# Will this change to a Trainium2 kernel pass its check?

The kernel runs 3 model parts in a row (fastc, vitl, phimoe) on the 8 cores of one Trainium2 chip. It is written with Tile and Bass and kept as a source tree under src/, which a build step joins into one file. The check builds it, runs it in the instruction-level simulator with the race detector on, and compares the outputs with a reference. The source before the change passes.

## The change

~~~diff
--- a/src/common/arena.py
+++ b/src/common/arena.py
@@ -15,6 +15,9 @@
         for n in self.shape[1:]:
             cells *= n
         return -(-cells * width_of(self.dtype) // 32) * 32
+def weight_bufs(w, first, last, dtype):
+    each = lambda s, i: s if isinstance(s, str) else s[i]
+    return [Buf(f"{w.name}{i}", w.shape(), dtype, each(first, i), each(last, i)) for i in range(w.pieces)]
 def layout(bufs, stages):
     at = {s: i for i, s in enumerate(stages)}
     placed, where = [], {}
--- a/src/common/context.py
+++ b/src/common/context.py
@@ -1,10 +1,11 @@
 from src.common.arena import Arena
 from src.common.flags import Flags
+from src.common.stream import Stream
 class Ctx:
     def __init__(self, tc, ins, outs, stack, bufs, stages):
         self.tc, self.nc, self.ins, self.outs = tc, tc.nc, ins, outs
         self.arena = Arena(tc, stack, bufs, stages)
-        self.flags = Flags(tc)
+        self.flags, self.stream = Flags(tc), Stream(tc)
         self.columns = {}
     def src(self, name):
         t = self.ins[name]
--- a/src/common/params.py
+++ b/src/common/params.py
@@ -7,16 +7,17 @@
         Buf(f"{group}_rows", [P, P], BF16, load, turned),
         Buf(f"{group}_cols", [P, rows], F32, load, last),
     ]
-def load(k, group, vectors, sources, engine):
+def load(k, group, vectors, sources, engine=None):
     rows = k.tile(f"{group}_rows")
     k.nc.vector.memset(rows[:], 0.0)
-    first = 0
+    first, copies = 0, []
     for name, count in vectors:
         for row, col, src in sources[name]:
             n, w = src.shape
-            engine.dma_start(rows[first + row : first + row + n, col : col + w], src)
+            copies.append((rows[first + row : first + row + n, col : col + w], src))
         k.columns[name] = (k.tile(f"{group}_cols"), first)
         first += count
+    k.stream.load([rows], copies, engine)
 def turn(k, group, bank):
     cols = k.tile(f"{group}_cols")
     n = cols.shape[1]
--- a/src/common/project.py
+++ b/src/common/project.py
@@ -1,7 +1,9 @@
 def held_weights(k, out, w, x, m0, m1):
-    chunks = w.shape[1]
+    tile = hasattr(w, "shape") and not callable(w.shape)
+    chunks = w.shape[1] if tile else w.chunks
     for c in range(chunks):
-        k.nc.tensor.matmul(out, lhsT=w[:, c, m0:m1], rhs=x(c), start=c == 0, stop=c == chunks - 1)
+        lhs = w[:, c, m0:m1] if tile else w.at(k, c, m0, m1)
+        k.nc.tensor.matmul(out, lhsT=lhs, rhs=x(c), start=c == 0, stop=c == chunks - 1)
 def held_rows(k, out, x, w, chunks):
     for c in range(chunks):
         k.nc.tensor.matmul(out, lhsT=x(c), rhs=w(c), start=c == 0, stop=c == chunks - 1)
--- /dev/null
+++ b/src/common/stream.py
@@ -0,0 +1,41 @@
+from concourse import mybir
+from src.common.types import P
+LANES = 12
+SYNC = mybir.DependencyInfo(mybir.DependencyClass.Sync, mybir.DependencyReason.DATA)
+class Stream:
+    def __init__(self, tc):
+        self.tc, self.nc, self.turn, self.after = tc, tc.nc, 0, None
+        self.lanes = [tc.alloc_semaphore(f"stream{i}") for i in range(LANES)]
+    def gate(self, inst):
+        self.after = inst
+    def load(self, tiles, copies, engine=None):
+        engine = engine or self.nc.sync
+        lane = self.lanes[self.turn % LANES]
+        self.turn += 1
+        done = {}
+        with self.tc.tile_critical(name=f"load_{tiles[0].tensor.name if hasattr(tiles[0], 'tensor') else self.turn}", done=done) as section:
+            for dst, src in copies:
+                engine.dma_start(dst, src).then_inc(lane, 16)
+            done[(lane, 16 * len(copies))] = [t[:] for t in tiles]
+        if self.after is not None:
+            self.tc.add_manual_dep(section, self.after.ins.name, SYNC, reason="stream gate")
+class Weight:
+    def __init__(self, name, source, rows, cols, axis="cols", pieces=1, part=P):
+        self.name, self.source, self.axis, self.pieces, self.part = name, source, axis, pieces, part
+        self.chunks, self.cols = rows // part, cols
+        self.step = (cols if axis == "cols" else self.chunks) // pieces
+    def shape(self):
+        return [self.part, self.chunks, self.step] if self.axis == "cols" else [self.part, self.step, self.cols]
+    def load(self, k, which=None):
+        src = k.src(self.source).rearrange("(c p) n -> p c n", p=self.part)
+        for i in range(self.pieces) if which is None else which:
+            at = slice(i * self.step, (i + 1) * self.step)
+            tile = k.tile(f"{self.name}{i}")
+            k.stream.load([tile], [(tile[:], src[:, :, at] if self.axis == "cols" else src[:, at, :])])
+    def at(self, k, chunk, lo, hi):
+        if self.axis == "cols":
+            i = lo // self.step
+            return k.tile(f"{self.name}{i}")[:, chunk, lo - i * self.step : hi - i * self.step]
+        i = chunk // self.step
+        return k.tile(f"{self.name}{i}")[:, chunk - i * self.step, lo:hi]
+
--- a/src/fastc/config.py
+++ b/src/fastc/config.py
@@ -1,3 +1,4 @@
+from src.common.stream import Weight
 D, HID, HEADS, HEAD = 512, 2048, 8, 64
 CH = D // 128
 TOKENS, A, B, HALO, TAPS = 1280, 32, 128, 4, 9
@@ -10,8 +11,15 @@
 HALF = WIN // 2
 EPS = 1e-5
 SCALE = 0.125
-FFN1 = dict(tag="f1", gain="g_f1", bias="b_f1", up="f1up", b_up="b_f1up", down="f1down", b_down="b_f1down", n=WIN)
-FFN2 = dict(tag="f2", gain="g_f2", bias="b_f2", up="f2up", b_up="b_f2up", down="f2down", n=OUT)
+W_F1UP = Weight("w_f1up", "fastc_w_f1up", D, HID, "cols", 4)
+W_F1DOWN = Weight("w_f1down", "fastc_w_f1down", HID, D, "rows", 4)
+W_O = Weight("w_o", "fastc_w_o", D, D, part=HEAD)
+W_PW1 = Weight("w_pw1", "fastc_w_pw1", D, 2 * D)
+W_PW2 = Weight("w_pw2", "fastc_w_pw2", D, D)
+W_F2UP = Weight("w_f2up", "fastc_w_f2up", D, HID, "cols", 4)
+W_F2DOWN = Weight("w_f2down", "fastc_w_f2down", HID, D, "rows", 4)
+FFN1 = dict(tag="f1", gain="g_f1", bias="b_f1", up=W_F1UP, b_up="b_f1up", down=W_F1DOWN, b_down="b_f1down", n=WIN)
+FFN2 = dict(tag="f2", gain="g_f2", bias="b_f2", up=W_F2UP, b_up="b_f2up", down=W_F2DOWN, n=OUT)
 EARLY = [("g_f1", 4), ("b_f1", 4), ("b_f1up", 16), ("b_f1down", 4), ("g_a", 4), ("b_a", 4), ("b_qk", 1), ("b_o", 4), ("g_c", 4), ("b_c", 4), ("b_pw1", 8)]
 LATE = [("taps", 36), ("g_dw", 4), ("b_dw", 4), ("b_pw2", 4), ("g_f2", 4), ("b_f2", 4), ("b_f2up", 16)]
 ALL8 = ("core_a", "core_b", "hbm")
--- a/src/fastc/conv.py
+++ b/src/fastc/conv.py
@@ -9,21 +9,22 @@
     flags[0, 0] = flags[7, 1] = 0.0
     table = k.nc.inline_tensor(flags, name="edge_flags")
     pid = k.nc.sync.partition_id()
-    k.nc.sync.dma_start(k.tile("edge")[:], table[bass.ds(pid, 1), :].rearrange("o e -> (o e)").partition_broadcast(128))
+    row = table[bass.ds(pid, 1), :].rearrange("o e -> (o e)").partition_broadcast(128)
+    k.stream.load([k.tile("edge")], [(k.tile("edge")[:], row)])
 def diagonals(k):
     diag, eye = k.tile("tap_diag"), k.tile("eye")
     for i in range(c.TAPS * c.CH):
         k.nc.gpsimd.tensor_scalar(diag[:, i, :], eye[:], k.col("taps", i), 0.5, OP.mult, OP.mult)
 def gated(k, x, bank, ring):
-    nc, h, w, glu = k.nc, k.tile("h_c"), k.tile("w_pw1"), k.tile("glu")
+    nc, h, glu = k.nc, k.tile("h_c"), k.tile("glu")
     cen, rstd = norm.feature_norm(k, "c", x, c.EPS, bank, k.tile("mean512"))
     norm.apply_features(k, cen, rstd[:], h, "g_c", "b_c")
     n, half, gate = c.WIN, k.tile("half_b"), k.tile("gate")
     for m in range(c.CH):
         ps = ring.next()
         a, g = ps[:, 0:n], ps[:, n : 2 * n]
-        held_weights(k, g, w, lambda j: h[:, j, :], c.D + m * 128, c.D + m * 128 + 128)
-        held_weights(k, a, w, lambda j: h[:, j, :], m * 128, m * 128 + 128)
+        held_weights(k, g, c.W_PW1, lambda j: h[:, j, :], c.D + m * 128, c.D + m * 128 + 128)
+        held_weights(k, a, c.W_PW1, lambda j: h[:, j, :], m * 128, m * 128 + 128)
         nc.vector.tensor_scalar(half[:, m : m + 1], k.col("b_pw1", c.CH + m), 0.5, None, OP.mult)
         nc.scalar.activation(gate[:], g, ACT.Tanh, scale=0.5, bias=half[:, m : m + 1])
         nc.vector.tensor_scalar(gate[:], gate[:], 1.0, None, OP.add)
@@ -39,13 +40,13 @@
             nc.tensor.matmul(ps[:, 0 : c.OUT], lhsT=diag[:, j * c.CH + m, :], rhs=glu[:, m, j : j + c.OUT], start=j == 0, stop=j == c.TAPS - 1)
         nc.scalar.copy(conv[:, m, :], ps[:, 0 : c.OUT])
 def project(k, x, out, bank, ring):
-    nc, act, w, conv = k.nc, k.tile("act"), k.tile("w_pw2"), k.tile("conv")
+    nc, act, conv = k.nc, k.tile("act"), k.tile("conv")
     cen, rstd = norm.feature_norm(k, "dw", conv, c.EPS, bank, k.tile("mean512"))
     for m in range(c.CH):
         nc.vector.tensor_tensor(conv[:, m, :], cen[:, m, :], rstd[:], OP.mult)
         nc.scalar.activation(act[:, m, :], conv[:, m, :], ACT.Silu, scale=k.col("g_dw", m), bias=k.col("b_dw", m))
     for m in range(c.CH):
         ps = ring.next()
-        held_weights(k, ps[:, 0 : c.OUT], w, lambda j: act[:, j, :], m * 128, m * 128 + 128)
+        held_weights(k, ps[:, 0 : c.OUT], c.W_PW2, lambda j: act[:, j, :], m * 128, m * 128 + 128)
         nc.vector.scalar_tensor_tensor(out[:, m, :], ps[:, 0 : c.OUT], k.col("b_pw2", m), x[:, m, c.HALO : c.HALO + c.OUT], OP.add, OP.add)
 
--- a/src/fastc/ffn.py
+++ b/src/fastc/ffn.py
@@ -4,7 +4,7 @@
 from src.fastc import config as c
 def hidden(k, x, f, bank, ring, per_bank):
     nc, n, tag = k.nc, f["n"], f["tag"]
-    h, hid, w = k.tile(f"h_{tag}"), k.tile(f"hid_{tag}"), k.tile(f"w_{f['up']}")
+    h, hid = k.tile(f"h_{tag}"), k.tile(f"hid_{tag}")
     cen, rstd = norm.feature_norm(k, tag, x, c.EPS, bank, k.tile("mean512"))
     norm.apply_features(k, cen, rstd[:], h, f["gain"], f["bias"])
     for m in range(0, c.HID // 128, per_bank):
@@ -12,22 +12,21 @@
         group = range(m, min(m + per_bank, c.HID // 128))
         for i in group:
             at = (i - m) * n
-            held_weights(k, ps[:, at : at + n], w, lambda j: h[:, j, :], i * 128, i * 128 + 128)
+            held_weights(k, ps[:, at : at + n], f["up"], lambda j: h[:, j, :], i * 128, i * 128 + 128)
         for i in group:
             at = (i - m) * n
             nc.scalar.activation(hid[:, i, :], ps[:, at : at + n], ACT.Silu, bias=k.col(f["b_up"], i))
     return hid
 def down(k, x, out, f, hid, banks):
-    nc, n, w = k.nc, f["n"], k.tile(f"w_{f['down']}")
+    nc, n = k.nc, f["n"]
     half, xh = k.tile("half_b"), k.tile("xh")
-    first = k.col(f["b_down"])
     for m in range(c.CH):
         nc.vector.tensor_scalar(half[:, m : m + 1], k.col(f["b_down"], m), 0.5, None, OP.mult)
         nc.gpsimd.tensor_scalar(xh[:, m, :], x[:, m, :], half[:, m : m + 1], None, OP.add)
     ps = [banks.next() for _ in range(c.CH)]
     for j in range(c.HID // 128):
         for m in range(c.CH):
-            nc.tensor.matmul(ps[m][:, 0:n], lhsT=w[:, j, m * 128 : m * 128 + 128], rhs=hid[:, j, :], start=j == 0, stop=j == 15)
+            nc.tensor.matmul(ps[m][:, 0:n], lhsT=f["down"].at(k, j, m * 128, m * 128 + 128), rhs=hid[:, j, :], start=j == 0, stop=j == 15)
     for m in range(c.CH):
         nc.vector.scalar_tensor_tensor(out[:, m, :], ps[m][:, 0:n], 0.5, xh[:, m, :], OP.mult, OP.add)
 
--- a/src/fastc/leave.py
+++ b/src/fastc/leave.py
@@ -4,7 +4,7 @@
 from src.fastc import config as c
 PARTS = (("b", c.B0, c.B), ("a", 0, c.A))
 def finish(k, x, hid, rings):
-    nc, w = k.nc, k.tile("w_f2down")
+    nc = k.nc
     for part, at, n in PARTS:
         res, y0 = k.tile(f"res_{part}"), k.tile(f"y0_{part}")
         turned = rings.next()
@@ -12,7 +12,7 @@
             nc.tensor.transpose(turned[0:n, m * 128 : m * 128 + 128], x[:, m, at : at + n], k.tile("eye32")[:])
         nc.vector.scalar_tensor_tensor(res[:], k.tile("b_row")[0:n, :], 0.5, turned[0:n, :], OP.mult, OP.add)
         ps = rings.next()
-        held_rows(k, ps[0:n, :], lambda j: hid[:, j, at : at + n], lambda j: w[:, j, :], 16)
+        held_rows(k, ps[0:n, :], lambda j: hid[:, j, at : at + n], lambda j: c.W_F2DOWN.at(k, j, 0, c.D), 16)
         nc.vector.scalar_tensor_tensor(res[:], ps[0:n, :], 0.5, res[:], OP.mult, OP.add)
         stats = norm.row_stats(k, f"r{part}", res[:], c.EPS)
         norm.row_apply(k, res[:], res[:], stats)
--- a/src/fastc/load.py
+++ b/src/fastc/load.py
@@ -2,23 +2,22 @@
 from src.common import params
 from src.common.types import BF16
 from src.fastc import config as c
-def weight(k, name, src):
-    tile = k.tile(name)
-    k.nc.sync.dma_start(tile[:], src.rearrange("(c p) n -> p c n", p=tile.shape[0]))
 def window(k):
     nc, x, tok = k.nc, k.src("fastc_x"), k.tile("x_tok")
     pid = nc.sync.partition_id()
     b = c.FIRST_B - c.HALO
     low = nc.s_assert_within(pid * c.A - ((pid + 7) // 8) * c.HALO, 0, c.TOKENS - c.HALO)
     high = nc.s_assert_within(pid * c.B + (c.FIRST_B + c.B) - (pid // 7) * c.HALO, 0, c.TOKENS - c.HALO)
-    for p, n, j, start in (
-        (4, 36, 0, pid * c.A),
-        (40, 48, 0, pid * c.B + b),
-        (0, 84, 1, pid * c.B + (b + 48)),
-        (0, 4, 0, low),
-        (84, 4, 1, high),
-    ):
-        nc.sync.dma_start(tok[p : p + n, j, :], x[bass.ds(start, n), :])
+    k.stream.load([tok], [
+        (tok[p : p + n, j, :], x[bass.ds(start, n), :])
+        for p, n, j, start in (
+            (4, 36, 0, pid * c.A),
+            (40, 48, 0, pid * c.B + b),
+            (0, 84, 1, pid * c.B + (b + 48)),
+            (0, 4, 0, low),
+            (84, 4, 1, high),
+        )
+    ])
 def vectors(k):
     get = lambda n: [(0, 0, params.whole(k.src(f"fastc_{n}")))]
     row = lambda n, col: (0, col, k.src(f"fastc_{n}").rearrange("(o p) -> o p", o=1))
@@ -27,15 +26,15 @@
         params.load(k, group, names, {n: special[n] if n in special else get(n) for n, _ in names}, k.nc.scalar)
 def rows(k):
     for tile, name in (("bv_row", "b_v"), ("b_row", "b_f2down"), ("g_out", "g_out"), ("b_out", "b_out")):
-        k.nc.scalar.dma_start(k.tile(tile)[:], k.src(f"fastc_{name}").partition_broadcast(128))
+        k.stream.load([k.tile(tile)], [(k.tile(tile)[:], k.src(f"fastc_{name}").partition_broadcast(128))], k.nc.scalar)
 def weights(k):
-    for name in ("f1up", "f1down", "qkv", "o", "pw1", "pw2", "f2up", "f2down"):
-        if name == "qkv":
-            for i, part in enumerate("qkv"):
-                src = k.src(f"fastc_w_{part}").rearrange("(c p) n -> p c n", p=128)
-                k.nc.sync.dma_start(k.tile("w_qkv")[:, :, i * 64 : i * 64 + 64], src)
-        else:
-            weight(k, f"w_{name}", k.src(f"fastc_w_{name}"))
+    c.W_F1UP.load(k)
+    c.W_F1DOWN.load(k)
+    w = k.tile("w_qkv")
+    parts = [(w[:, :, i * 64 : i * 64 + 64], k.src(f"fastc_w_{n}").rearrange("(c p) n -> p c n", p=128)) for i, n in enumerate("qkv")]
+    k.stream.load([w], parts)
+    for weight in (c.W_O, c.W_PW1, c.W_PW2, c.W_F2UP, c.W_F2DOWN):
+        weight.load(k)
 def turn_window(k, ring):
     nc, tok, x0 = k.nc, k.tile("x_tok"), k.tile("x0")
     n = c.HALF
--- a/src/fastc/mix.py
+++ b/src/fastc/mix.py
@@ -11,9 +11,9 @@
         nc.vector.tensor_copy(win[:, :, at + n : at + n + h], cut(first + n)[:, :, 0:h])
     exchange.turn_over(k, got[:], win[:], "R p S t -> S p R t", got[:])
 def project(k, x, out, ring):
-    nc, got, w = k.nc, k.tile("mix_got"), k.tile("w_o")
+    nc, got = k.nc, k.tile("mix_got")
     for m in range(c.CH):
         ps = ring.next()
-        held_weights(k, ps[:, 0 : c.WIN], w, lambda r: got[:, r, :], m * 128, m * 128 + 128)
+        held_weights(k, ps[:, 0 : c.WIN], c.W_O, lambda r: got[:, r, :], m * 128, m * 128 + 128)
         nc.vector.scalar_tensor_tensor(out[:, m, :], ps[:, 0 : c.WIN], k.col("b_o", m), x[:, m, :], OP.add, OP.add)
 
--- a/src/fastc/plan.py
+++ b/src/fastc/plan.py
@@ -1,5 +1,5 @@
 from src.common import attention, norm, params
-from src.common.arena import Buf
+from src.common.arena import Buf, weight_bufs
 from src.common.types import BF16, F32, P
 from src.fastc import config as c
 def bufs():
@@ -47,15 +47,10 @@
         Buf("res_a", [c.A, c.D], F32, "leave", "leave"),
         Buf("y0_b", [P, c.D], BF16, "leave", "v_mix"),
         Buf("y0_a", [c.A, c.D], BF16, "leave", "leave"),
-        Buf("w_f1up", [P, c.CH, c.HID], BF16, "start", "f1"),
-        Buf("w_f1down", [P, 16, c.D], BF16, "start", "f1"),
         Buf("w_qkv", [P, c.CH, 192], BF16, "start", "qkv"),
-        Buf("w_o", [c.HEAD, 8, c.D], BF16, "start", "mix"),
-        Buf("w_pw1", [P, c.CH, 2 * c.D], BF16, "start", "conv"),
-        Buf("w_pw2", [P, c.CH, c.D], BF16, "start", "conv"),
-        Buf("w_f2up", [P, c.CH, c.HID], BF16, "start", "f2"),
-        Buf("w_f2down", [P, 16, c.D], BF16, "start", "leave"),
     ]
+    for w, last in ((c.W_F1UP, "f1"), (c.W_F1DOWN, "f1"), (c.W_O, "mix"), (c.W_PW1, "conv"), (c.W_PW2, "conv"), (c.W_F2UP, "f2"), (c.W_F2DOWN, "leave")):
+        out += weight_bufs(w, "start", last, BF16)
     out += params.plan("early", c.EARLY, "start", "start", "conv") + params.plan("late", c.LATE, "start", "qkv", "f2")
     for tag, n, first, last in (("f1", c.WIN, "f1", "f1"), ("a", c.WIN, "qkv", "qkv"), ("c", c.WIN, "conv", "conv"), ("dw", c.OUT, "conv", "conv"), ("f2", c.OUT, "f2", "f2")):
         out += norm.plan(tag, c.CH, n, first, last)
--- a/src/fastc/rope.py
+++ b/src/fastc/rope.py
@@ -1,9 +1,9 @@
 from src.common.types import BF16, OP
 from src.fastc import config as c
 def load(k):
-    for i, name in enumerate(("cos", "sin")):
-        src = k.src(f"fastc_{name}").rearrange("(b p) d -> p b d", p=128)
-        k.nc.scalar.dma_start(k.tile("cos_n")[:, i, :, :], src)
+    nat = k.tile("cos_n")
+    copies = [(nat[:, i, :, :], k.src(f"fastc_{n}").rearrange("(b p) d -> p b d", p=128)) for i, n in enumerate(("cos", "sin"))]
+    k.stream.load([nat], copies, k.nc.scalar)
 def make(k, ring):
     nc, nat, rep, table = k.nc, k.tile("cos_n"), k.tile("cos_r"), k.tile("cos_t")
     for g in range(4):
--- a/src/phimoe/config.py
+++ b/src/phimoe/config.py
@@ -1,3 +1,4 @@
+from src.common.stream import Weight
 D, HALF, HEAD, GROUPS, PAST = 2048, 1024, 128, 4, 256
 CH, IN = D // 128, HALF // 128
 SEQS, OWN, FIRST = 32, 16, 992
@@ -16,4 +17,8 @@
     "phimoe_v_past": ("hbm", HEADS, None, None),
 }
 VECTORS = [("p_g_a", 16), ("p_b_a", 16), ("p_cos", 1), ("p_sin", 1)]
+W_Q = Weight("pw_q", "phimoe_w_q", D, 512)
+W_K = Weight("pw_k", "phimoe_w_k", D, HEAD)
+W_V = Weight("pw_v", "phimoe_w_v", D, HEAD)
+W_O = Weight("pw_o", "phimoe_w_o", 512, D)
 
--- a/src/phimoe/leave.py
+++ b/src/phimoe/leave.py
@@ -2,11 +2,11 @@
 from src.common.types import F32, OP
 from src.phimoe import config as c
 def project(k, ring):
-    nc, mix, w, part = k.nc, k.tile("p_mix"), k.tile("pw_o"), k.tile("p_part")
+    nc, mix, part = k.nc, k.tile("p_mix"), k.tile("p_part")
     for at in range(0, c.D, 512):
         ps = ring.next()
         for g in range(c.GROUPS):
-            nc.tensor.matmul(ps[0 : c.OWN, :], lhsT=mix[:, g, :], rhs=w[:, g, at : at + 512], start=g == 0, stop=g == c.GROUPS - 1)
+            nc.tensor.matmul(ps[0 : c.OWN, :], lhsT=mix[:, g, :], rhs=c.W_O.at(k, g, at, at + 512), start=g == 0, stop=g == c.GROUPS - 1)
         nc.vector.tensor_copy(part[:, at : at + 512], ps[0 : c.OWN, :])
 def finish(k, all1):
     nc, got, x, y = k.nc, k.tile("p_all"), k.tile("p_xf"), k.tile("y2")
--- a/src/phimoe/load.py
+++ b/src/phimoe/load.py
@@ -1,15 +1,14 @@
 from src.common import params
-from src.fastc.load import weight
 from src.phimoe import config as c
-def early(k):
-    q = k.nc.sync
+def run(k):
     for tile, name in (("p_kn", "k_past"), ("p_v", "v_past")):
-        q.dma_start(k.tile(tile)[:], k.src(f"phimoe_{name}").rearrange("b o (p two) d -> p b (o two) d", two=2))
+        src = k.src(f"phimoe_{name}").rearrange("b o (p two) d -> p b (o two) d", two=2)
+        k.stream.load([k.tile(tile)], [(k.tile(tile)[:], src)])
     row = lambda n: k.src(f"phimoe_{n}")
     sources = {"p_g_a": [(0, 0, params.whole(row("g_a")))], "p_b_a": [(0, 0, params.whole(row("b_a")))]}
     for n in ("cos", "sin"):
         sources[f"p_{n}"] = [(0, 0, row(n)), (0, 64, row(n))]
-    params.load(k, "phimoe", c.VECTORS, sources, q)
-    for n in "qkvo":
-        weight(k, f"pw_{n}", k.src(f"phimoe_w_{n}"))
+    params.load(k, "phimoe", c.VECTORS, sources)
+    for weight in (c.W_Q, c.W_K, c.W_V, c.W_O):
+        weight.load(k)
 
--- a/src/phimoe/plan.py
+++ b/src/phimoe/plan.py
@@ -1,16 +1,12 @@
 from src.common import norm, params
-from src.common.arena import Buf
+from src.common.arena import Buf, weight_bufs
 from src.common.types import BF16, F32, P
 from src.phimoe import config as c
 def bufs():
     out = [
-        Buf("pw_q", [P, c.CH, 512], BF16, "v_down", "p_in"),
-        Buf("pw_k", [P, c.CH, c.HEAD], BF16, "v_down", "p_in"),
-        Buf("pw_v", [P, c.CH, c.HEAD], BF16, "v_down", "p_in"),
-        Buf("pw_o", [P, c.GROUPS, c.D], BF16, "v_down", "p_out"),
-        Buf("p_kn", [P, c.OWN, 2, c.HEAD], BF16, "v_down", "v_leave"),
+        Buf("p_kn", [P, c.OWN, 2, c.HEAD], BF16, "v_up", "v_leave"),
         Buf("p_kt", [P, c.OWN, c.PAST], BF16, "v_leave", "p_attn"),
-        Buf("p_v", [P, c.OWN, 2, c.HEAD], BF16, "v_down", "p_attn"),
+        Buf("p_v", [P, c.OWN, 2, c.HEAD], BF16, "v_up", "p_attn"),
         Buf("p_turn", [P, P], BF16, "v_leave", "p_in"),
         Buf("p_swap", [P, P], BF16, "v_leave", "v_leave"),
         Buf("p_mask", [c.ROWS, c.OWN], F32, "v_leave", "p_attn"),
@@ -32,5 +28,7 @@
         Buf("p_xf", [c.SEQS, c.HALF], BF16, "p_out", "p_out"),
         Buf("y2", [c.SEQS, c.D], BF16, "p_out", "p_out"),
     ]
-    return out + params.plan("phimoe", c.VECTORS, "v_down", "v_leave", "p_in") + norm.row_plan("pn", "p_in", "p_in")
+    for w, last in ((c.W_Q, "p_in"), (c.W_K, "p_in"), (c.W_V, "p_in"), (c.W_O, "p_out")):
+        out += weight_bufs(w, "v_up", last, BF16)
+    return out + params.plan("phimoe", c.VECTORS, "v_up", "v_leave", "p_in") + norm.row_plan("pn", "p_in", "p_in")
 
--- a/src/phimoe/qkv.py
+++ b/src/phimoe/qkv.py
@@ -21,9 +21,9 @@
     n = c.OWN
     ps = ring.next()
     for g in range(c.GROUPS + 1):
-        w, at = (k.tile("pw_q"), g * 128) if g < c.GROUPS else (k.tile("pw_k"), 0)
+        w, at = (c.W_Q, g * 128) if g < c.GROUPS else (c.W_K, 0)
         for j in range(c.CH):
-            nc.tensor.matmul(ps[:, g * n : g * n + n], lhsT=w[:, j, at : at + 128], rhs=h[:, j, :], start=j == 0, stop=j == c.CH - 1)
+            nc.tensor.matmul(ps[:, g * n : g * n + n], lhsT=w.at(k, j, at, at + 128), rhs=h[:, j, :], start=j == 0, stop=j == c.CH - 1)
     nc.vector.tensor_copy(qk[:], ps[:, 0 : qk.shape[1]])
     turned = ring.next()
     nc.tensor.matmul(turned[:, 0 : qk.shape[1]], lhsT=k.tile("p_turn")[:], rhs=qk[:], start=True, stop=True)
@@ -32,6 +32,6 @@
     nc.vector.tensor_copy(k.tile("p_k")[:], turned[:, c.ROWS : c.ROWS + n])
     ps = ring.next()
     for j in range(c.CH):
-        nc.tensor.matmul(ps[0:n, 0:128], lhsT=h[:, j, :], rhs=k.tile("pw_v")[:, j, :], start=j == 0, stop=j == c.CH - 1)
+        nc.tensor.matmul(ps[0:n, 0:128], lhsT=h[:, j, :], rhs=c.W_V.at(k, j, 0, 128), start=j == 0, stop=j == c.CH - 1)
     nc.vector.tensor_copy(k.tile("p_vn")[:], ps[0:n, 0:128])
 
--- a/src/schedule.py
+++ b/src/schedule.py
@@ -57,14 +57,14 @@
     f_conv.diagonals(k)
     f_qkv.project(k, low)
     ar.enter("attn")
+    v_load.first(k)
     f_attend.run(k)
     ar.enter("mix")
-    v_load.early(k)
     f_mix.send(k)
     f_mix.project(k, k.tile("x1"), k.tile("x2"), low)
     ar.enter("conv")
     f_conv.gated(k, k.tile("x2"), high, low)
-    v_load.out_weight(k)
+    v_load.second(k)
     f_conv.taps(k, low)
     f_conv.project(k, k.tile("x2"), k.tile("x3"), high, low)
     ar.enter("f2")
@@ -79,20 +79,20 @@
     turn(k, "vitl", low)
     v_fold.run(k, high)
     ar.enter("v_in")
-    v_load.mlp(k)
     v_qkv.spread(k, low)
     v_mix.residual(k)
     v_qkv.project(k, low)
     ar.enter("v_attn")
+    v_load.third(k)
     v_attend.run(k)
     ar.enter("v_mix")
     v_mix.send(k)
     v_mix.project(k, low)
     v_mix.normed(k, high)
     ar.enter("v_up")
+    p_load.run(k)
     v_mlp.up(k, low)
     ar.enter("v_down")
-    p_load.early(k)
     v_mlp.down(k, wide)
     ar.enter("v_leave")
     return v_leave.gather(k)
--- a/src/vitl/config.py
+++ b/src/vitl/config.py
@@ -1,3 +1,4 @@
+from src.common.stream import Weight
 D, HALF, HID, HEAD = 1024, 512, 4096, 64
 CH, IN = D // 128, HALF // 128
 TOKENS, OWN = 1024, 128
@@ -7,4 +8,7 @@
 ALL8 = ("core_a", "core_b", "hbm")
 SHARDS = {f"vitl_w_{n}": (None, ALL8) for n in "qkv"} | {f"vitl_b_{n}": (ALL8,) for n in "qkv"}
 VECTORS = [("v_g_a", 8), ("v_b_a", 8), ("v_b_q", 1), ("v_b_k", 1), ("v_g_m", 8), ("v_b_m", 8), ("v_b_up", 32)]
+W_O = Weight("vw_o", "vitl_w_o", D, D, "rows", 2)
+W_UP = Weight("vw_up", "vitl_w_up", D, HID, "cols", 8)
+W_DOWN = Weight("vw_down", "vitl_w_down", HID, D, "rows", 8)
 
--- a/src/vitl/load.py
+++ b/src/vitl/load.py
@@ -1,18 +1,17 @@
 from src.common import params
-from src.fastc.load import weight
 from src.vitl import config as c
-def early(k):
-    for i, part in enumerate("qkv"):
-        src = k.src(f"vitl_w_{part}").rearrange("(c p) n -> p c n", p=128)
-        k.nc.sync.dma_start(k.tile("vw_raw")[:, :, i * 128 : i * 128 + 128], src)
-    sources = {n: [(0, 0, params.whole(k.src("vitl_" + n[2:])))] for n, _ in c.VECTORS}
-    params.load(k, "vitl", c.VECTORS, sources, k.nc.sync)
-    k.nc.sync.dma_start(k.tile("vb_row")[:], k.src("vitl_b_v").partition_broadcast(128))
-def out_weight(k):
-    weight(k, "vw_o", k.src("vitl_w_o"))
-def mlp(k):
-    for tile, name in (("vo_row", "b_o"), ("vd_row", "b_down")):
-        k.nc.sync.dma_start(k.tile(tile)[:], k.src(f"vitl_{name}").partition_broadcast(128))
-    weight(k, "vw_up", k.src("vitl_w_up"))
-    weight(k, "vw_down", k.src("vitl_w_down"))
+def first(k):
+    raw = k.tile("vw_raw")
+    parts = [(raw[:, :, i * 128 : i * 128 + 128], k.src(f"vitl_w_{n}").rearrange("(c p) n -> p c n", p=128)) for i, n in enumerate("qkv")]
+    k.stream.load([raw], parts)
+    params.load(k, "vitl", c.VECTORS, {n: [(0, 0, params.whole(k.src("vitl_" + n[2:])))] for n, _ in c.VECTORS})
+    for tile, name in (("vb_row", "b_v"), ("vo_row", "b_o"), ("vd_row", "b_down")):
+        k.stream.load([k.tile(tile)], [(k.tile(tile)[:], k.src(f"vitl_{name}").partition_broadcast(128))])
+    c.W_O.load(k)
+    c.W_UP.load(k, range(3))
+def second(k):
+    c.W_UP.load(k, range(3, 8))
+    c.W_DOWN.load(k, range(3))
+def third(k):
+    c.W_DOWN.load(k, range(3, 8))
 
--- a/src/vitl/mix.py
+++ b/src/vitl/mix.py
@@ -11,11 +11,11 @@
         at = slice(i * c.HALF, i * c.HALF + c.HALF)
         k.nc.gpsimd.tensor_tensor(res[:, at], k.tile("vo_row")[:, at], y0[:], OP.add)
 def project(k, ring):
-    nc, got, w, res = k.nc, k.tile("v_got"), k.tile("vw_o"), k.tile("v_res")
+    nc, got, res = k.nc, k.tile("v_got"), k.tile("v_res")
     for half in range(2):
         at = slice(half * 512, half * 512 + 512)
         ps = ring.next()
-        held_rows(k, ps[:], lambda j: got[:, j, :], lambda j: w[:, j, at], 8)
+        held_rows(k, ps[:], lambda j: got[:, j, :], lambda j: c.W_O.at(k, j, at.start, at.stop), 8)
         nc.vector.tensor_tensor(res[:, at], ps[:], res[:, at], OP.add)
 def normed(k, ring):
     nc, res, hn, h = k.nc, k.tile("v_res"), k.tile("v_hn"), k.tile("v_h")
--- a/src/vitl/mlp.py
+++ b/src/vitl/mlp.py
@@ -2,22 +2,22 @@
 from src.common.types import ACT, OP
 from src.vitl import config as c
 def up(k, ring):
-    nc, h, hid, w, bias = k.nc, k.tile("v_h"), k.tile("v_hid"), k.tile("vw_up"), k.tile("v_bup")
+    nc, h, hid, bias = k.nc, k.tile("v_h"), k.tile("v_hid"), k.tile("v_bup")
     cols, first = k.columns["v_b_up"]
     nc.vector.tensor_scalar(bias[:], cols[:, first : first + 32], c.GATE, None, OP.mult)
     for m in range(0, 32, 4):
         ps = ring.next()
         for i in range(4):
-            held_weights(k, ps[:, i * 128 : i * 128 + 128], w, lambda j: h[:, j, :], (m + i) * 128, (m + i) * 128 + 128)
+            held_weights(k, ps[:, i * 128 : i * 128 + 128], c.W_UP, lambda j: h[:, j, :], (m + i) * 128, (m + i) * 128 + 128)
         for i in range(4):
             nc.scalar.activation(hid[:, m + i, :], ps[:, i * 128 : i * 128 + 128], ACT.Silu, bias=bias[:, m + i : m + i + 1], scale=c.GATE)
 def down(k, ring):
-    nc, hid, w, res, y1 = k.nc, k.tile("v_hid"), k.tile("vw_down"), k.tile("v_res"), k.tile("y1")
+    nc, hid, res, y1 = k.nc, k.tile("v_hid"), k.tile("v_res"), k.tile("y1")
     ps = [ring.next(), ring.next()]
     for j in range(32):
         for half in range(2):
             at = slice(half * 512, half * 512 + 512)
-            nc.tensor.matmul(ps[half][:], lhsT=hid[:, j, :], rhs=w[:, j, at], start=j == 0, stop=j == 31)
+            nc.tensor.matmul(ps[half][:], lhsT=hid[:, j, :], rhs=c.W_DOWN.at(k, j, at.start, at.stop), start=j == 0, stop=j == 31)
     for half in range(2):
         at = slice(half * 512, half * 512 + 512)
         nc.vector.scalar_tensor_tensor(y1[:, at], ps[half][:], 1.0 / c.GATE, res[:, at], OP.mult, OP.add)
--- a/src/vitl/plan.py
+++ b/src/vitl/plan.py
@@ -1,16 +1,16 @@
 from src.common import attention, norm, params
-from src.common.arena import Buf
+from src.common.arena import Buf, weight_bufs
 from src.common.types import BF16, F32, P
 from src.vitl import config as c
 def bufs():
     out = [
-        Buf("vw_raw", [P, c.CH, 384], BF16, "mix", "v_fold"),
+        Buf("vw_raw", [P, c.CH, 384], BF16, "attn", "v_fold"),
         Buf("vw_half", [P, 384], F32, "v_fold", "v_fold"),
         Buf("vw_qkv", [P, c.IN, 384], BF16, "v_fold", "v_in"),
         Buf("vb_col", [P, c.CH], BF16, "v_fold", "v_fold"),
         Buf("vb_wide", [P, c.CH, P], BF16, "v_fold", "v_fold"),
         Buf("vb_qk", [P, 2], F32, "v_fold", "v_in"),
-        Buf("vb_row", [P, P], BF16, "mix", "v_fold"),
+        Buf("vb_row", [P, P], BF16, "attn", "v_fold"),
         Buf("vb_v", [P, P], F32, "v_fold", "v_in"),
         Buf("vx_n", [P, c.HALF], BF16, "v_in", "v_in"),
         Buf("vx_own", [P, c.IN, c.OWN], BF16, "v_in", "v_in"),
@@ -19,21 +19,21 @@
         Buf("v_mix", [P, c.TOKENS], BF16, "v_attn", "v_mix"),
         Buf("v_got", [P, 8, c.OWN], BF16, "v_attn", "v_mix"),
         Buf("v_res", [P, c.D], F32, "v_in", "v_down"),
-        Buf("vo_row", [P, c.D], BF16, "v_in", "v_mix"),
-        Buf("vd_row", [P, c.D], BF16, "v_in", "v_mix"),
+        Buf("vo_row", [P, c.D], BF16, "attn", "v_mix"),
+        Buf("vd_row", [P, c.D], BF16, "attn", "v_mix"),
         Buf("v_hn", [P, c.D], BF16, "v_mix", "v_mix"),
         Buf("v_h", [P, c.CH, c.OWN], BF16, "v_mix", "v_up"),
         Buf("v_bup", [P, 32], F32, "v_up", "v_up"),
         Buf("v_hid", [P, 32, c.OWN], BF16, "v_up", "v_down"),
         Buf("y1", [P, c.D], BF16, "v_down", "v_leave"),
-        Buf("vw_o", [P, 8, c.D], BF16, "conv", "v_mix"),
-        Buf("vw_up", [P, c.CH, c.HID], BF16, "v_in", "v_up"),
-        Buf("vw_down", [P, 32, c.D], BF16, "v_in", "v_down"),
     ]
     out += attention.plan("va", 2, 2 * c.TOKENS // 256, c.TOKENS, "v_attn", "v_attn")
     for h in range(2):
         out += [Buf(f"v_q{h}", [c.HEAD + 1, c.TOKENS], BF16, "v_in", "v_attn"), Buf(f"v_k{h}", [c.HEAD + 1, c.TOKENS], BF16, "v_in", "v_attn")]
-    out += params.plan("vitl", c.VECTORS, "mix", "v_fold", "v_up")
+    out += weight_bufs(c.W_O, "attn", "v_mix", BF16)
+    out += weight_bufs(c.W_UP, ["attn"] * 3 + ["conv"] * 5, "v_up", BF16)
+    out += weight_bufs(c.W_DOWN, ["conv"] * 3 + ["v_attn"] * 5, "v_down", BF16)
+    out += params.plan("vitl", c.VECTORS, "attn", "v_fold", "v_up")
     out += norm.row_plan("v0", "v_in", "v_in") + norm.row_plan("v1", "v_mix", "v_mix")
     return out
 
~~~

## Review

The change moves weight loads into critical sections with twelve shared semaphore lanes and splits some of the weights into pieces. How does the arena place buffers, and what does it do when a stage is entered?

~~~text
$ cat -n src/common/arena.py | sed -n '1,63p'
1	from typing import NamedTuple
2	from src.common.types import F32, P, PSUM, width_of
3	SBUF_BYTES = 206 * 1024
4	BANK_BYTES = 2048
5	BANKS = 8
6	class Buf(NamedTuple):
7	    name: str
8	    shape: list
9	    dtype: object
10	    first: str
11	    last: str
12	    @property
13	    def nbytes(self):
14	        cells = 1
15	        for n in self.shape[1:]:
16	            cells *= n
17	        return -(-cells * width_of(self.dtype) // 32) * 32
18	def layout(bufs, stages):
19	    at = {s: i for i, s in enumerate(stages)}
20	    placed, where = [], {}
21	    order = sorted(bufs, key=lambda b: -b.nbytes * (1 + at[b.last] - at[b.first]))
22	    for b in order:
23	        lo, hi = at[b.first], at[b.last]
24	        assert lo <= hi, b
25	        busy = sorted((o, o + n) for o, n, f, l in placed if f <= hi and lo <= l)
26	        off = 0
27	        for start, end in busy:
28	            if off + b.nbytes <= start:
29	                break
30	            off = max(off, end)
31	        assert off + b.nbytes <= SBUF_BYTES, f"no room for {b.name}: {off} + {b.nbytes}"
32	        assert b.name not in where, b.name
33	        placed.append((off, b.nbytes, lo, hi))
34	        where[b.name] = off
35	    return where
36	class Arena:
37	    def __init__(self, tc, stack, bufs, stages):
38	        self.bufs = {b.name: b for b in bufs}
39	        self.where = layout(bufs, stages)
40	        self.sbuf = stack.enter_context(tc.tile_pool(name="arena", bufs=1))
41	        self.psum = stack.enter_context(tc.tile_pool(name="banks", bufs=1, space=PSUM))
42	        self.live, self.order, self.now = {}, list(stages), 0
43	    def enter(self, stage):
44	        assert self.order.index(stage) >= self.now, stage
45	        self.now = self.order.index(stage)
46	    def tile(self, name):
47	        b = self.bufs[name]
48	        span = self.order.index(b.first), self.order.index(b.last)
49	        assert span[0] <= self.now <= span[1], f"{name} used in stage {self.order[self.now]}, planned {b.first} to {b.last}"
50	        if name not in self.live:
51	            self.live[name] = self.sbuf.tile(b.shape, b.dtype, name=name, tag=name, offset=self.where[name])
52	        return self.live[name]
53	    def banks(self, first, count=1, dtype=F32):
54	        cols = count * BANK_BYTES // width_of(dtype)
55	        tag = f"bank{first}x{count}{dtype}"
56	        return self.psum.tile([P, cols], dtype, name=tag.replace(".", "_"), tag=tag, offset=first * BANK_BYTES)
57	class Ring:
58	    def __init__(self, arena, firsts, width=1):
59	        self.arena, self.firsts, self.width, self.turn = arena, list(firsts), width, 0
60	    def next(self, dtype=F32):
61	        first = self.firsts[self.turn % len(self.firsts)]
62	        self.turn += 1
63	        return self.arena.banks(first, self.width, dtype)
~~~

The arena places buffers greedily by size times stage span inside 206 KiB and asserts a stage span. In which order do stages, loads and users run?

~~~text
$ cat -n src/schedule.py | sed -n '1,80p'
1	from contextlib import ExitStack
2	from src.common import consts
3	from src.common.arena import Ring
4	from src.common.context import Ctx
5	from src.common.params import turn
6	from src.fastc import attend as f_attend
7	from src.fastc import config as f_config
8	from src.fastc import conv as f_conv
9	from src.fastc import ffn as f_ffn
10	from src.fastc import leave as f_leave
11	from src.fastc import load as f_load
12	from src.fastc import mix as f_mix
13	from src.fastc import plan as f_plan
14	from src.fastc import qkv as f_qkv
15	from src.fastc import rope as f_rope
16	from src.phimoe import attend as p_attend
17	from src.phimoe import leave as p_leave
18	from src.phimoe import load as p_load
19	from src.phimoe import plan as p_plan
20	from src.phimoe import prepare as p_prepare
21	from src.phimoe import qkv as p_qkv
22	from src.vitl import attend as v_attend
23	from src.vitl import fold as v_fold
24	from src.vitl import leave as v_leave
25	from src.vitl import load as v_load
26	from src.vitl import mix as v_mix
27	from src.vitl import mlp as v_mlp
28	from src.vitl import plan as v_plan
29	from src.vitl import qkv as v_qkv
30	STAGES = ["start", "f1", "qkv", "attn", "mix", "conv", "f2", "leave", "v_fold", "v_in", "v_attn", "v_mix", "v_up", "v_down", "v_leave", "p_in", "p_attn", "p_out"]
31	def run(tc, ins, outs):
32	    with ExitStack() as stack:
33	        bufs = consts.plan("start", "p_out") + f_plan.bufs() + v_plan.bufs() + p_plan.bufs()
34	        k = Ctx(tc, ins, outs, stack, bufs, STAGES)
35	        fastc(k)
36	        y1 = vitl(k)
37	        phimoe(k, y1)
38	def fastc(k):
39	    ar = k.arena
40	    low, high, one = Ring(ar, [0, 1, 2, 3]), Ring(ar, [4, 5, 6, 7]), Ring(ar, [7])
41	    f_load.window(k)
42	    f_load.vectors(k)
43	    f_load.rows(k)
44	    f_rope.load(k)
45	    f_conv.edges(k)
46	    f_load.weights(k)
47	    consts.make(k)
48	    f_load.turn_window(k, low)
49	    turn(k, "early", low)
50	    ar.enter("f1")
51	    hid = f_ffn.hidden(k, k.tile("x0"), f_config.FFN1, high, low, 2)
52	    f_ffn.down(k, k.tile("x0"), k.tile("x1"), f_config.FFN1, hid, high)
53	    ar.enter("qkv")
54	    f_qkv.spread(k, k.tile("x1"), high)
55	    turn(k, "late", low)
56	    f_rope.make(k, low)
57	    f_conv.diagonals(k)
58	    f_qkv.project(k, low)
59	    ar.enter("attn")
60	    f_attend.run(k)
61	    ar.enter("mix")
62	    v_load.early(k)
63	    f_mix.send(k)
64	    f_mix.project(k, k.tile("x1"), k.tile("x2"), low)
65	    ar.enter("conv")
66	    f_conv.gated(k, k.tile("x2"), high, low)
67	    v_load.out_weight(k)
68	    f_conv.taps(k, low)
69	    f_conv.project(k, k.tile("x2"), k.tile("x3"), high, low)
70	    ar.enter("f2")
71	    hid = f_ffn.hidden(k, k.tile("x3"), f_config.FFN2, high, low, 3)
72	    ar.enter("leave")
73	    f_leave.finish(k, k.tile("x3"), hid, high)
74	    f_leave.gather(k)
75	def vitl(k):
76	    ar = k.arena
77	    low, high, wide = Ring(ar, [0, 1, 2, 3]), Ring(ar, [4, 5, 6, 7]), Ring(ar, [6, 7])
78	    ar.enter("v_fold")
79	    turn(k, "vitl", low)
80	    v_fold.run(k, high)
~~~

src/schedule.py showed the order up to line 80. The new loader uses tile_critical, done and add_manual_dep. Which docs lines describe done counts and reuse of one semaphore by sections?

~~~text
$ grep -rnE 'done=|done\[|tile_critical' docs
(library or docs, not printed)
~~~

docs/trainium-docs/programming-models/02-tile.md lines 118 to 160 describe sections and say that values listed under done= count from the section's entry, which lets sections share a semaphore. What else do lines 112 to 172 require for shared semaphores, values and outside accesses?

~~~text
$ cat -n docs/trainium-docs/programming-models/02-tile.md | sed -n '112,172p'
(library or docs, not printed)
~~~

Lines 112 to 172 showed, for semaphores listed under done=, that sections may share one, that a section's own increments wait for the count of the section before, and that, for a listed tile, Tile adds a wait for the tile's value to code that comes later and depends on what the body does with the tile. Which lines of the Tile page describe tiles placed with offset=?

~~~text
$ grep -rnE 'offset=|overlap|release|traced order|priority|deadlock' docs/trainium-docs/programming-models/02-tile.md
(library or docs, not printed)
~~~

Hand-placed tiles are described from line 46 of docs/trainium-docs/programming-models/02-tile.md on. What do those lines require when tiles overlap and are written by sections?

~~~text
$ cat -n docs/trainium-docs/programming-models/02-tile.md | sed -n '46,110p'
(library or docs, not printed)
~~~

src/fastc/plan.py holds one of the four buffer lists from which the arena is laid out (src/schedule.py line 33). Which buffers, sizes and spans does it list?

~~~text
$ cat -n src/fastc/plan.py | sed -n '1,65p'
1	from src.common import attention, norm, params
2	from src.common.arena import Buf
3	from src.common.types import BF16, F32, P
4	from src.fastc import config as c
5	def bufs():
6	    wide = lambda n: [P, c.CH, n]
7	    out = [
8	        Buf("x_tok", [c.HALF, 2, c.D], BF16, "start", "start"),
9	        Buf("x0", wide(c.WIN), F32, "start", "f1"),
10	        Buf("xh", wide(c.WIN), F32, "f1", "f1"),
11	        Buf("x1", wide(c.WIN), F32, "f1", "mix"),
12	        Buf("x2", wide(c.WIN), F32, "mix", "conv"),
13	        Buf("x3", wide(c.OUT), F32, "conv", "leave"),
14	        Buf("h_f1", wide(c.WIN), BF16, "f1", "f1"),
15	        Buf("hid_f1", [P, c.HID // P, c.WIN], BF16, "f1", "f1"),
16	        Buf("h_own", wide(c.OWN), BF16, "qkv", "qkv"),
17	        Buf("h_all", [P, 8, c.CH, c.OWN], BF16, "start", "qkv"),
18	        Buf("h_a", [P, c.CH, c.FIRST_B], BF16, "qkv", "qkv"),
19	        Buf("cos_n", [P, 2, 10, 32], BF16, "start", "qkv"),
20	        Buf("cos_r", [P, 2, 10, 4, 32], BF16, "qkv", "qkv"),
21	        Buf("cos_t", [P, 2, 8, c.OWN], BF16, "qkv", "qkv"),
22	        Buf("swap", [P, P], BF16, "qkv", "qkv"),
23	        Buf("qk", [P, 8, c.OWN], BF16, "qkv", "qkv"),
24	        Buf("qk_c", [P, 3, c.OWN], BF16, "qkv", "qkv"),
25	        Buf("qk_s", [P, 3, c.OWN], BF16, "qkv", "qkv"),
26	        Buf("q_aug", [c.HEAD + 1, c.TOKENS], BF16, "qkv", "attn"),
27	        Buf("k_aug", [c.HEAD + 1, c.TOKENS], BF16, "qkv", "attn"),
28	        Buf("v_ext", [P, 10, c.HEAD + 1], BF16, "qkv", "attn"),
29	        Buf("bv_row", [P, c.HEAD], BF16, "start", "qkv"),
30	        Buf("mix_nat", [c.HEAD, 1408], BF16, "attn", "mix"),
31	        Buf("mix_win", [c.HEAD, 8, c.WIN], BF16, "mix", "mix"),
32	        Buf("mix_got", [c.HEAD, 8, c.WIN], BF16, "start", "mix"),
33	        Buf("h_c", wide(c.WIN), BF16, "conv", "conv"),
34	        Buf("gate", [P, c.WIN], F32, "conv", "conv"),
35	        Buf("glu", wide(c.WIN), BF16, "conv", "conv"),
36	        Buf("edge", [P, 2], F32, "start", "conv"),
37	        Buf("tap_diag", [P, c.TAPS * c.CH, P], BF16, "qkv", "conv"),
38	        Buf("conv", wide(c.OUT), F32, "conv", "conv"),
39	        Buf("act", wide(c.OUT), BF16, "conv", "conv"),
40	        Buf("h_f2", wide(c.OUT), BF16, "f2", "f2"),
41	        Buf("hid_f2", [P, c.HID // P, c.OUT], BF16, "f2", "leave"),
42	        Buf("half_b", [P, c.CH], F32, "f1", "conv"),
43	        Buf("b_row", [P, c.D], BF16, "start", "leave"),
44	        Buf("g_out", [P, c.D], BF16, "start", "leave"),
45	        Buf("b_out", [P, c.D], BF16, "start", "leave"),
46	        Buf("res_b", [P, c.D], F32, "leave", "leave"),
47	        Buf("res_a", [c.A, c.D], F32, "leave", "leave"),
48	        Buf("y0_b", [P, c.D], BF16, "leave", "v_mix"),
49	        Buf("y0_a", [c.A, c.D], BF16, "leave", "leave"),
50	        Buf("w_f1up", [P, c.CH, c.HID], BF16, "start", "f1"),
51	        Buf("w_f1down", [P, 16, c.D], BF16, "start", "f1"),
52	        Buf("w_qkv", [P, c.CH, 192], BF16, "start", "qkv"),
53	        Buf("w_o", [c.HEAD, 8, c.D], BF16, "start", "mix"),
54	        Buf("w_pw1", [P, c.CH, 2 * c.D], BF16, "start", "conv"),
55	        Buf("w_pw2", [P, c.CH, c.D], BF16, "start", "conv"),
56	        Buf("w_f2up", [P, c.CH, c.HID], BF16, "start", "f2"),
57	        Buf("w_f2down", [P, 16, c.D], BF16, "start", "leave"),
58	    ]
59	    out += params.plan("early", c.EARLY, "start", "start", "conv") + params.plan("late", c.LATE, "start", "qkv", "f2")
60	    for tag, n, first, last in (("f1", c.WIN, "f1", "f1"), ("a", c.WIN, "qkv", "qkv"), ("c", c.WIN, "conv", "conv"), ("dw", c.OUT, "conv", "conv"), ("f2", c.OUT, "f2", "f2")):
61	        out += norm.plan(tag, c.CH, n, first, last)
62	    out += attention.plan("fa", 1, c.TOKENS // 256, c.TOKENS, "attn", "attn")
63	    for tag in ("rb", "ra"):
64	        out += norm.row_plan(tag, "leave", "leave")
65	    return out
~~~

The plan lists h_all and mix_got from start. Whether remote writes into v_got and its peers keep their cover after a new layout is open. Which lines send across cores, open sections, signal or allocate semaphores?

~~~text
$ grep -rnE 'tile_critical|remote|collective|handshake|flags\.|exchange\.|barrier|alloc_semaphore|manual_dep|sem_clear|broadcast_send|_got|p_all|vx_|h_all|partition_id' src
src/vitl/mix.py:6:    got = k.tile("v_got")
src/vitl/mix.py:7:    exchange.turn_over(k, got[:], k.tile("v_mix")[:], "R p (S t) -> S p R t", got[:])
src/vitl/mix.py:14:    nc, got, w, res = k.nc, k.tile("v_got"), k.tile("vw_o"), k.tile("v_res")
src/vitl/plan.py:15:        Buf("vx_n", [P, c.HALF], BF16, "v_in", "v_in"),
src/vitl/plan.py:16:        Buf("vx_own", [P, c.IN, c.OWN], BF16, "v_in", "v_in"),
src/vitl/plan.py:17:        Buf("vx_all", [P, 8, c.IN, c.OWN], BF16, "v_in", "v_in"),
src/vitl/plan.py:20:        Buf("v_got", [P, 8, c.OWN], BF16, "v_attn", "v_mix"),
src/vitl/leave.py:7:    exchange.everywhere(k, dst, k.tile("y1")[:], "R p f -> S R p f", all1[:, :])
src/vitl/qkv.py:6:    nc, xn, own, al = k.nc, k.tile("vx_n"), k.tile("vx_own"), k.tile("vx_all")
src/vitl/qkv.py:13:    exchange.everywhere(k, al[:], own[:], "R p c t -> S p R c t", al[:])
src/vitl/qkv.py:15:    nc, al, w, v = k.nc, k.tile("vx_all"), k.tile("vw_qkv"), k.tile("v_ext2")
src/common/flags.py:7:                self.sems[name] = self.tc.alloc_semaphore(name)
src/common/attention.py:22:        with self.k.tc.tile_critical(name="attention", done=done):
src/common/exchange.py:7:    with k.tc.collective(replica_groups=GROUPS, shared_outs=[tile], sems=1) as cc:
src/common/exchange.py:9:        inc = cc.remote_dma_broadcast_einops(out, src, remote_sem=recv, **how)
src/phimoe/plan.py:31:        Buf("p_all", [c.SEQS, 4, c.D], F32, "p_out", "p_out"),
src/phimoe/leave.py:12:    nc, got, x, y = k.nc, k.tile("p_all"), k.tile("p_xf"), k.tile("y2")
src/phimoe/leave.py:14:    exchange.everywhere(k, parts[:, :, :], k.tile("p_part")[:], "R p f -> S R p f", parts[:, :, :])
src/phimoe/qkv.py:7:    pid = nc.sync.partition_id()
src/fastc/mix.py:6:    nc, nat, win, got = k.nc, k.tile("mix_nat"), k.tile("mix_win"), k.tile("mix_got")
src/fastc/mix.py:12:    exchange.turn_over(k, got[:], win[:], "R p S t -> S p R t", got[:])
src/fastc/mix.py:14:    nc, got, w = k.nc, k.tile("mix_got"), k.tile("w_o")
src/fastc/plan.py:17:        Buf("h_all", [P, 8, c.CH, c.OWN], BF16, "start", "qkv"),
src/fastc/plan.py:32:        Buf("mix_got", [c.HEAD, 8, c.WIN], BF16, "start", "mix"),
src/fastc/leave.py:26:        exchange.everywhere(k, dst, k.tile(f"y0_{part}")[:], "R p f -> S R p f", all0[:, :])
src/fastc/conv.py:11:    pid = k.nc.sync.partition_id()
src/fastc/load.py:10:    pid = nc.sync.partition_id()
src/fastc/qkv.py:8:    nc, own, al = k.nc, k.tile("h_own"), k.tile("h_all")
src/fastc/qkv.py:15:    exchange.everywhere(k, al[:], own[:], "R p c t -> S p R c t", al[:])
src/fastc/qkv.py:17:    nc, al, w = k.nc, k.tile("h_all"), k.tile("w_qkv")
~~~

The grep showed one collective in src/common/exchange.py line 7, one other section in src/common/attention.py line 22 and Flags as the place that calls alloc_semaphore. Memory needs the remaining Buf lines with their spans. Which Buf lines stand in src/common?

~~~text
$ grep -rnE 'Buf\(|plan\(|^(D|CH|TOKENS|WIN|OUT|OWN|HALF|FIRST|B0|SEQS|ROWS|HEADS|SMALL|A|HALO|CHUNK)\b.*=|return \[|for .* in .*:$' src/common
src/common/params.py:3:def plan(group, vectors, load, turned, last):
src/common/params.py:6:    return [
src/common/params.py:7:        Buf(f"{group}_rows", [P, P], BF16, load, turned),
src/common/params.py:8:        Buf(f"{group}_cols", [P, rows], F32, load, last),
src/common/params.py:14:    for name, count in vectors:
src/common/params.py:15:        for row, col, src in sources[name]:
src/common/flags.py:5:        for name in names:
src/common/flags.py:19:        for name, count in self.counts.items():
src/common/norm.py:4:def plan(tag, chunks, n, first, last):
src/common/norm.py:5:    return [
src/common/norm.py:6:        Buf(f"{tag}_xb", [P, chunks, n], BF16, first, last),
src/common/norm.py:7:        Buf(f"{tag}_cen", [P, chunks, n], BF16, first, last),
src/common/norm.py:8:        Buf(f"{tag}_rstd", [P, n], F32, first, last),
src/common/norm.py:9:        Buf(f"{tag}_var", [P, 2, n], F32, first, last),
src/common/norm.py:17:    for c in range(chunks):
src/common/norm.py:19:    for c in range(chunks):
src/common/norm.py:23:    for c in range(chunks):
src/common/norm.py:31:    for c in range(cen.shape[1]):
src/common/norm.py:34:def row_plan(tag, first, last):
src/common/norm.py:35:    return [Buf(f"{tag}_st", [P, 2, 6], F32, first, last), Buf(f"{tag}_mv", [P, 4], F32, first, last)]
src/common/norm.py:41:    for i in range(pieces):
src/common/arena.py:6:class Buf(NamedTuple):
src/common/arena.py:15:        for n in self.shape[1:]:
src/common/arena.py:22:    for b in order:
src/common/arena.py:27:        for start, end in busy:
src/common/project.py:3:    for c in range(chunks):
src/common/project.py:6:    for c in range(chunks):
src/common/consts.py:4:def plan(first, last):
src/common/consts.py:5:    return [
src/common/consts.py:6:        Buf("eye", [P, P], BF16, first, last),
src/common/consts.py:7:        Buf("eye32", [P, P], F32, first, last),
src/common/consts.py:8:        Buf("mean512", [P, P], BF16, first, last),
src/common/consts.py:18:    for a, b in ((0, 1), (1, 0)):
src/common/attention.py:3:D, Q, QB = 64, 256, 128
src/common/attention.py:23:            for s in range(-2, n + 3):
src/common/attention.py:42:        for j in range(2, self.n_t - 1):
src/common/attention.py:57:        for start, width in self.pieces:
src/common/attention.py:60:            for a in range(0, width, 512):
src/common/attention.py:68:        for i, (_, width) in enumerate(self.pieces):
src/common/attention.py:86:        for qb in range(2):
(47 lines in all)
~~~

Among the hazards are the arena fit, lost waits on shared bytes, lane counts and queue blocking. Which sizes and spans does src/phimoe/plan.py list?

~~~text
$ cat -n src/phimoe/plan.py | sed -n '1,35p'
1	from src.common import norm, params
2	from src.common.arena import Buf
3	from src.common.types import BF16, F32, P
4	from src.phimoe import config as c
5	def bufs():
6	    out = [
7	        Buf("pw_q", [P, c.CH, 512], BF16, "v_down", "p_in"),
8	        Buf("pw_k", [P, c.CH, c.HEAD], BF16, "v_down", "p_in"),
9	        Buf("pw_v", [P, c.CH, c.HEAD], BF16, "v_down", "p_in"),
10	        Buf("pw_o", [P, c.GROUPS, c.D], BF16, "v_down", "p_out"),
11	        Buf("p_kn", [P, c.OWN, 2, c.HEAD], BF16, "v_down", "v_leave"),
12	        Buf("p_kt", [P, c.OWN, c.PAST], BF16, "v_leave", "p_attn"),
13	        Buf("p_v", [P, c.OWN, 2, c.HEAD], BF16, "v_down", "p_attn"),
14	        Buf("p_turn", [P, P], BF16, "v_leave", "p_in"),
15	        Buf("p_swap", [P, P], BF16, "v_leave", "v_leave"),
16	        Buf("p_mask", [c.ROWS, c.OWN], F32, "v_leave", "p_attn"),
17	        Buf("p_x", [c.OWN, c.HALF], BF16, "p_in", "p_in"),
18	        Buf("p_xn", [c.OWN, c.HALF], BF16, "p_in", "p_in"),
19	        Buf("p_h", [P, c.CH, c.OWN], BF16, "p_in", "p_in"),
20	        Buf("p_qk", [P, (c.GROUPS + 1) * c.OWN], BF16, "p_in", "p_in"),
21	        Buf("p_q", [P, c.OWN, c.GROUPS], BF16, "p_in", "p_attn"),
22	        Buf("p_k", [P, c.OWN], BF16, "p_in", "p_attn"),
23	        Buf("p_vn", [c.OWN, c.HEAD], BF16, "p_in", "p_attn"),
24	        Buf("p_st", [P, 2, c.ROWS], F32, "p_attn", "p_attn"),
25	        Buf("p_s", [c.ROWS, c.KEYS], F32, "p_attn", "p_attn"),
26	        Buf("p_stat", [c.ROWS, 4], F32, "p_attn", "p_attn"),
27	        Buf("p_p", [c.ROWS, c.KEYS], BF16, "p_attn", "p_attn"),
28	        Buf("p_pt", [P, 3, c.ROWS], BF16, "p_attn", "p_attn"),
29	        Buf("p_mix", [P, c.GROUPS, c.OWN], BF16, "p_attn", "p_out"),
30	        Buf("p_part", [c.OWN, c.D], F32, "p_out", "p_out"),
31	        Buf("p_all", [c.SEQS, 4, c.D], F32, "p_out", "p_out"),
32	        Buf("p_xf", [c.SEQS, c.HALF], BF16, "p_out", "p_out"),
33	        Buf("y2", [c.SEQS, c.D], BF16, "p_out", "p_out"),
34	    ]
35	    return out + params.plan("phimoe", c.VECTORS, "v_down", "v_leave", "p_in") + norm.row_plan("pn", "p_in", "p_in")
~~~

Which sizes and spans does src/vitl/plan.py list before the change?

~~~text
$ cat -n src/vitl/plan.py | sed -n '1,38p'
1	from src.common import attention, norm, params
2	from src.common.arena import Buf
3	from src.common.types import BF16, F32, P
4	from src.vitl import config as c
5	def bufs():
6	    out = [
7	        Buf("vw_raw", [P, c.CH, 384], BF16, "mix", "v_fold"),
8	        Buf("vw_half", [P, 384], F32, "v_fold", "v_fold"),
9	        Buf("vw_qkv", [P, c.IN, 384], BF16, "v_fold", "v_in"),
10	        Buf("vb_col", [P, c.CH], BF16, "v_fold", "v_fold"),
11	        Buf("vb_wide", [P, c.CH, P], BF16, "v_fold", "v_fold"),
12	        Buf("vb_qk", [P, 2], F32, "v_fold", "v_in"),
13	        Buf("vb_row", [P, P], BF16, "mix", "v_fold"),
14	        Buf("vb_v", [P, P], F32, "v_fold", "v_in"),
15	        Buf("vx_n", [P, c.HALF], BF16, "v_in", "v_in"),
16	        Buf("vx_own", [P, c.IN, c.OWN], BF16, "v_in", "v_in"),
17	        Buf("vx_all", [P, 8, c.IN, c.OWN], BF16, "v_in", "v_in"),
18	        Buf("v_ext2", [P, 8, 2, c.HEAD + 1], BF16, "v_in", "v_attn"),
19	        Buf("v_mix", [P, c.TOKENS], BF16, "v_attn", "v_mix"),
20	        Buf("v_got", [P, 8, c.OWN], BF16, "v_attn", "v_mix"),
21	        Buf("v_res", [P, c.D], F32, "v_in", "v_down"),
22	        Buf("vo_row", [P, c.D], BF16, "v_in", "v_mix"),
23	        Buf("vd_row", [P, c.D], BF16, "v_in", "v_mix"),
24	        Buf("v_hn", [P, c.D], BF16, "v_mix", "v_mix"),
25	        Buf("v_h", [P, c.CH, c.OWN], BF16, "v_mix", "v_up"),
26	        Buf("v_bup", [P, 32], F32, "v_up", "v_up"),
27	        Buf("v_hid", [P, 32, c.OWN], BF16, "v_up", "v_down"),
28	        Buf("y1", [P, c.D], BF16, "v_down", "v_leave"),
29	        Buf("vw_o", [P, 8, c.D], BF16, "conv", "v_mix"),
30	        Buf("vw_up", [P, c.CH, c.HID], BF16, "v_in", "v_up"),
31	        Buf("vw_down", [P, 32, c.D], BF16, "v_in", "v_down"),
32	    ]
33	    out += attention.plan("va", 2, 2 * c.TOKENS // 256, c.TOKENS, "v_attn", "v_attn")
34	    for h in range(2):
35	        out += [Buf(f"v_q{h}", [c.HEAD + 1, c.TOKENS], BF16, "v_in", "v_attn"), Buf(f"v_k{h}", [c.HEAD + 1, c.TOKENS], BF16, "v_in", "v_attn")]
36	    out += params.plan("vitl", c.VECTORS, "mix", "v_fold", "v_up")
37	    out += norm.row_plan("v0", "v_in", "v_in") + norm.row_plan("v1", "v_mix", "v_mix")
38	    return out
~~~

Worked through with bytes times span, the large buffers of the new arena end at 200704 at v_up, which leaves 10240 bytes for eye32 and the small buffers, so the fit looks closed. The row writes inside one section have no order among themselves, so their regions have to be disjoint. Which row and column ranges do the sources in src/fastc/load.py give?

~~~text
$ cat -n src/fastc/load.py | sed -n '1,46p'
1	from concourse import bass
2	from src.common import params
3	from src.common.types import BF16
4	from src.fastc import config as c
5	def weight(k, name, src):
6	    tile = k.tile(name)
7	    k.nc.sync.dma_start(tile[:], src.rearrange("(c p) n -> p c n", p=tile.shape[0]))
8	def window(k):
9	    nc, x, tok = k.nc, k.src("fastc_x"), k.tile("x_tok")
10	    pid = nc.sync.partition_id()
11	    b = c.FIRST_B - c.HALO
12	    low = nc.s_assert_within(pid * c.A - ((pid + 7) // 8) * c.HALO, 0, c.TOKENS - c.HALO)
13	    high = nc.s_assert_within(pid * c.B + (c.FIRST_B + c.B) - (pid // 7) * c.HALO, 0, c.TOKENS - c.HALO)
14	    for p, n, j, start in (
15	        (4, 36, 0, pid * c.A),
16	        (40, 48, 0, pid * c.B + b),
17	        (0, 84, 1, pid * c.B + (b + 48)),
18	        (0, 4, 0, low),
19	        (84, 4, 1, high),
20	    ):
21	        nc.sync.dma_start(tok[p : p + n, j, :], x[bass.ds(start, n), :])
22	def vectors(k):
23	    get = lambda n: [(0, 0, params.whole(k.src(f"fastc_{n}")))]
24	    row = lambda n, col: (0, col, k.src(f"fastc_{n}").rearrange("(o p) -> o p", o=1))
25	    special = {"b_qk": [row("b_q", 0), row("b_k", c.HEAD)], "taps": [(0, 0, k.src("fastc_taps").rearrange("j (c p) -> (j c) p", p=128))]}
26	    for group, names in (("early", c.EARLY), ("late", c.LATE)):
27	        params.load(k, group, names, {n: special[n] if n in special else get(n) for n, _ in names}, k.nc.scalar)
28	def rows(k):
29	    for tile, name in (("bv_row", "b_v"), ("b_row", "b_f2down"), ("g_out", "g_out"), ("b_out", "b_out")):
30	        k.nc.scalar.dma_start(k.tile(tile)[:], k.src(f"fastc_{name}").partition_broadcast(128))
31	def weights(k):
32	    for name in ("f1up", "f1down", "qkv", "o", "pw1", "pw2", "f2up", "f2down"):
33	        if name == "qkv":
34	            for i, part in enumerate("qkv"):
35	                src = k.src(f"fastc_w_{part}").rearrange("(c p) n -> p c n", p=128)
36	                k.nc.sync.dma_start(k.tile("w_qkv")[:, :, i * 64 : i * 64 + 64], src)
37	        else:
38	            weight(k, f"w_{name}", k.src(f"fastc_w_{name}"))
39	def turn_window(k, ring):
40	    nc, tok, x0 = k.nc, k.tile("x_tok"), k.tile("x0")
41	    n = c.HALF
42	    for j in range(2):
43	        ps = ring.next(BF16)
44	        for i in range(c.CH):
45	            nc.tensor.transpose(ps[:, i * n : i * n + n], tok[:, j, i * 128 : i * 128 + 128], k.tile("eye")[0:n, 0:n])
46	        nc.vector.tensor_copy(x0[:, :, j * n : j * n + n], ps[:, 0 : c.CH * n].rearrange("p (c n) -> p c n", n=n))
~~~

The row regions printed for window and b_qk start apart. The semaphore limit and the shape and tensor attributes of Tile stay open. The arena, lanes and shared bytes were worked through. Does the changed kernel pass the check?

## Verdict

1. The change splits some weights into pieces, moves the vitl and phimoe loads earlier except vw_down3 to 7, which move later, and issues loads in sections with done on twelve shared lanes. Before, ordinary DMAs had Tile's own waits.
2. Lanes: the Tile page, lines 147 and 157, counts listed values from section entry and makes a section's own increments wait while the section before it on that semaphore is unfinished. Each DMA adds 16 and the listed value is 16 times the copies, so one wait cannot meet another load's increments.
3. Shared bytes: lines 48 and 153 keep the wait for earlier users, and by line 153 a later reader of a tile listed under done= waits until that tile's value is reached. arena.py line 49 asserts spans at each k.tile call; the new spans match the moved loads.
4. Arena fit, arena.py lines 21 to 34: at v_up, pw_o ends at 16384, vw_up and vw_down0 to 2 at 106496, pw_q0 at 122880, p_v at 131072, vw_down3 to 7 at 172032, p_kn at 180224, v_res at 184320, v_hid at 192512, pw_k0 and pw_v0 at 200704, eye32 at 201216, of 210944. Small buffers fit behind.
5. Writes in one section: window regions (load.py lines 14 to 20) and b_qk columns 0 and 64 are disjoint.
6. Queue order: waits point to work traced earlier, so a cycle is unlikely. exchange.py line 7 lists the receiving tile.
7. Open: semaphore limit, tensor attributes of Tile; each weighs little. Passing is likely.

Forecast: passes.

## The check

~~~text
tile_stack_fastc_vitl_phimoe.py: 40 modules, 1330 lines
Relative error of output 0 in the simulator: 3.961e-03
Relative error of output 1 in the simulator: 4.667e-03
Relative error of output 2 in the simulator: 5.623e-03
1 passed
~~~

## What the pass rests on

The kernel passed, with relative errors between 3.961e-03 and 5.623e-03. Its safety rests in part on the listed count in src/common/stream.py, which equals 16 times the copies. Which lib lines describe SemaphoreRace and RaceCondition, so that the failure of a smaller listed count can be named?

~~~text
$ grep -rnE 'SemaphoreRace|RaceCondition|different increments|uninitialized' lib/concourse
(library or docs, not printed)
~~~

Which text do the lines of src/common/stream.py hold now, and where does the listed count stand?

~~~text
$ cat -n src/common/stream.py | sed -n '1,41p'
1	from concourse import mybir
2	from src.common.types import P
3	LANES = 12
4	SYNC = mybir.DependencyInfo(mybir.DependencyClass.Sync, mybir.DependencyReason.DATA)
5	class Stream:
6	    def __init__(self, tc):
7	        self.tc, self.nc, self.turn, self.after = tc, tc.nc, 0, None
8	        self.lanes = [tc.alloc_semaphore(f"stream{i}") for i in range(LANES)]
9	    def gate(self, inst):
10	        self.after = inst
11	    def load(self, tiles, copies, engine=None):
12	        engine = engine or self.nc.sync
13	        lane = self.lanes[self.turn % LANES]
14	        self.turn += 1
15	        done = {}
16	        with self.tc.tile_critical(name=f"load_{tiles[0].tensor.name if hasattr(tiles[0], 'tensor') else self.turn}", done=done) as section:
17	            for dst, src in copies:
18	                engine.dma_start(dst, src).then_inc(lane, 16)
19	            done[(lane, 16 * len(copies))] = [t[:] for t in tiles]
20	        if self.after is not None:
21	            self.tc.add_manual_dep(section, self.after.ins.name, SYNC, reason="stream gate")
22	class Weight:
23	    def __init__(self, name, source, rows, cols, axis="cols", pieces=1, part=P):
24	        self.name, self.source, self.axis, self.pieces, self.part = name, source, axis, pieces, part
25	        self.chunks, self.cols = rows // part, cols
26	        self.step = (cols if axis == "cols" else self.chunks) // pieces
27	    def shape(self):
28	        return [self.part, self.chunks, self.step] if self.axis == "cols" else [self.part, self.step, self.cols]
29	    def load(self, k, which=None):
30	        src = k.src(self.source).rearrange("(c p) n -> p c n", p=self.part)
31	        for i in range(self.pieces) if which is None else which:
32	            at = slice(i * self.step, (i + 1) * self.step)
33	            tile = k.tile(f"{self.name}{i}")
34	            k.stream.load([tile], [(tile[:], src[:, :, at] if self.axis == "cols" else src[:, at, :])])
35	    def at(self, k, chunk, lo, hi):
36	        if self.axis == "cols":
37	            i = lo // self.step
38	            return k.tile(f"{self.name}{i}")[:, chunk, lo - i * self.step : hi - i * self.step]
39	        i = chunk // self.step
40	        return k.tile(f"{self.name}{i}")[:, chunk - i * self.step, lo:hi]
~~~

The search pointed to lib/concourse/race_detector.pyi lines 41 to 54 and 141; src/common/stream.py line 19 lists tiles at 16 times the copies, while line 18 adds 16 per copy. What does the detector raise for a wait that several unfinished DMAs can meet?

~~~text
$ cat -n lib/concourse/race_detector.pyi | sed -n '55,134p'
(library or docs, not printed)
~~~

Which docs lines say what is reported when a wait on a semaphore can be met by increments of several DMAs?

~~~text
$ grep -rnE 'SemaphoreRace|semaphore race|RaceCondition|two DMAs|several DMAs' docs
(library or docs, not printed)
~~~

Lines 55 to 134 of the detector stub did not show what it raises for such a wait; docs/trainium-docs/engines/05-dma-engines.md line 152 says that, with two DMAs in flight on one semaphore, a wait for the earlier one's full count can pass before that one has fully landed, because the later one's first engine completions fill the count. If readers may go on at 16 while a section adds 16 per copy, does the check fail, and how?

Line 19 of src/common/stream.py lists the tiles at 16 times the number of copies, the sum of all increments from line 18. That count tells readers that every transfer of a section has landed. The patch keeps the total for the next section on the lane but lists the tiles at 16. Sections with several copies, such as the five of x_tok or the three of w_qkv, then release readers when any 16 of the increments have arrived, so the wait can be met by different transfers and the reader is not ordered behind the remaining ones.

~~~diff
--- a/src/common/stream.py
+++ b/src/common/stream.py
@@ -16,7 +16,8 @@
         with self.tc.tile_critical(name=f"load_{tiles[0].tensor.name if hasattr(tiles[0], 'tensor') else self.turn}", done=done) as section:
             for dst, src in copies:
                 engine.dma_start(dst, src).then_inc(lane, 16)
-            done[(lane, 16 * len(copies))] = [t[:] for t in tiles]
+            done[(lane, 16 * len(copies))] = []
+            done[(lane, 16)] = [t[:] for t in tiles]
         if self.after is not None:
             self.tc.add_manual_dep(section, self.after.ins.name, SYNC, reason="stream gate")
 class Weight:
~~~

semaphore race: the build should accept the patch, and in the run a wait for 16 on a stream lane, likely that of x_tok, can be met by increments of different transfers, so SemaphoreRace should be raised.

~~~text
tile_stack_fastc_vitl_phimoe.py: 40 modules, 1331 lines
E   concourse.bass_interp.WorkerRaceCondition: Worker process crashed during simulation: 1 (exit code 1), 2 (exit code 1), 3 (exit code 1), 4 (exit code 1), 5 (exit code 1), 6 (exit code 1), 7 (exit code 1)
E   Worker 1 raised bass_rust.SemaphoreRace: PE (I-4061) waits for semaphore $101 stream0 >= 16, which can be met by SP (I-151) (incremented it to 16) and also by SP (I-154) (incremented it to 64): on hardware the wait may pass after either.
E   (The other workers' errors are in this exception's `raised`, and on stderr.)
1 failed
~~~

## Why

In src/common/stream.py, line 18 adds 16 to a lane per copy, and line 19 lists the load's tiles at 16 times the copies. x_tok is the first load traced, so it takes stream0, and its five copies add 80. With this count the changed kernel passed. With the tiles listed at 16 instead, worker 1 raised SemaphoreRace: PE's wait for stream0 >= 16 could be met by SP (I-151), which brought it to 16, and also by SP (I-154), which brought it to 64. The message names no tile; the values fit the first and fourth copies of x_tok. No run isolates the arena fit, the twelve lanes or the moved loads. In these runs, stream loads listed at the sum of their copies' increments passed, and listing those of several copies at 16 failed.

Read before the verdict: src/common/arena.py:1-63, src/schedule.py:1-80, docs/trainium-docs/programming-models/02-tile.md:112-172, docs/trainium-docs/programming-models/02-tile.md:46-110, src/fastc/plan.py:1-65, src/phimoe/plan.py:1-35, src/vitl/plan.py:1-38, src/fastc/load.py:1-46.
